# Will this change to a Trainium2 kernel pass its check?

The kernel runs 3 model parts in a row (commandr, nemotron, minicpmd) on the 8 cores of one Trainium2 chip. It is written with Tile and Bass and kept as a source tree under src/, which a build step joins into one file. The check builds it, runs it in the instruction-level simulator with the race detector on, and compares the outputs with a reference. The source before the change passes.

## The change

~~~diff
--- a/src/common/stream.py
+++ b/src/common/stream.py
@@ -51,14 +51,14 @@
             _, a, b = src.shape
             step = max(1, PIECE // (2 * b))
             pieces += [(view[:, i : min(a, i + step), :], src[:, i : min(a, i + step), :]) for i in range(0, a, step)]
-        for i, (view, src) in enumerate(pieces):
-            self._start(f"load_{key}_{i}".replace(".", "_"), tile, view, src)
-    def _start(self, name, tile, view, src):
-        tc, sem, made = self.pg.tc, self.sems[len(self.sections) % SEMS], self.sections
-        with tc.tile_critical(name=name, done={(sem, 16): [tile]}) as section:
-            self.pg.nc.sync.dma_start(out=view, in_=src).then_inc(sem, 16)
-        if len(made) >= self.depth:
-            tc.add_manual_dep(section, made[-self.depth].name, AFTER, reason="pieces in flight")
+        tc, nc, made, sem = self.pg.tc, self.pg.nc, self.sections, self.sems[len(self.sections) % SEMS]
+        with tc.tile_critical(name=f"load_{key}".replace(".", "_"), done={(sem, 16 * len(pieces)): [tile]}) as section:
+            for i, (view, src) in enumerate(pieces):
+                if i >= self.depth:
+                    nc.sync.wait_ge(sem, 16 * (i - self.depth + 1))
+                nc.sync.dma_start(out=view, in_=src).then_inc(sem, 16)
+        if len(made) > 1:
+            tc.add_manual_dep(section, made[-2].name, AFTER, reason="loads in flight")
         if self.gate is not None:
             tc.add_manual_dep(section, self.gate.ins.name, AFTER, reason="loads keep clear of an exchange")
         made.append(section)
~~~

## Review

The change replaces one critical section per piece with one section per load in src/common/stream.py. Which semaphores, depth and gate does this file set, and what pieces can one load hold?

~~~text
$ cat -n src/common/stream.py | sed -n '1,75p'
1	from concourse import mybir
2	from src.common.base import BF, P
3	SEMS = 16
4	PIECE = 4096
5	AFTER = mybir.DependencyInfo(mybir.DependencyClass.Sync, mybir.DependencyReason.DATA)
6	class Stream:
7	    def __init__(self, pg, size, depth):
8	        self.pg, self.size, self.depth = pg, size, depth
9	        self.sems = [pg.tc.alloc_semaphore(f"stream{i}") for i in range(SEMS)]
10	        self.queue, self.open, self.head = [], [], 0
11	        self.views, self.freed, self.sections, self.gate = {}, set(), [], None
12	    def add(self, loads):
13	        self.queue += loads
14	    def pace(self, depth):
15	        self.depth = depth
16	    def hold(self, wait):
17	        self.gate = wait
18	    def _fits(self, size):
19	        if not self.open:
20	            return 0
21	        tail = self.open[0][1]
22	        if self.head > tail:
23	            if self.head + size <= self.size:
24	                return self.head
25	            return 0 if size <= tail else None
26	        return self.head if self.head + size <= tail else None
27	    def pump(self):
28	        while self.queue:
29	            key, parts, *name = self.queue[0]
30	            size = -(-sum(2 * v.shape[1] * v.shape[2] for v in parts) // 32) * 32
31	            if name:
32	                slot = self.pg.sb(name[0], [P, size // 2])
33	            else:
34	                at = self._fits(size)
35	                if at is None:
36	                    return
37	                self.open.append((key, at, at + size))
38	                self.head = at + size
39	                slot = self.pg.arena.at("ring", at, [P, size // 2], BF, "w")
40	            self.queue.pop(0)
41	            views, first = [], 0
42	            for src in parts:
43	                p, a, b = src.shape
44	                views.append(slot[0:p, first : first + a * b].rearrange("p (a b) -> p a b", b=b))
45	                first += a * b
46	            self.fill(key, slot, list(zip(views, parts)))
47	            self.views[key] = views
48	    def fill(self, key, tile, copies):
49	        pieces = []
50	        for view, src in copies:
51	            _, a, b = src.shape
52	            step = max(1, PIECE // (2 * b))
53	            pieces += [(view[:, i : min(a, i + step), :], src[:, i : min(a, i + step), :]) for i in range(0, a, step)]
54	        for i, (view, src) in enumerate(pieces):
55	            self._start(f"load_{key}_{i}".replace(".", "_"), tile, view, src)
56	    def _start(self, name, tile, view, src):
57	        tc, sem, made = self.pg.tc, self.sems[len(self.sections) % SEMS], self.sections
58	        with tc.tile_critical(name=name, done={(sem, 16): [tile]}) as section:
59	            self.pg.nc.sync.dma_start(out=view, in_=src).then_inc(sem, 16)
60	        if len(made) >= self.depth:
61	            tc.add_manual_dep(section, made[-self.depth].name, AFTER, reason="pieces in flight")
62	        if self.gate is not None:
63	            tc.add_manual_dep(section, self.gate.ins.name, AFTER, reason="loads keep clear of an exchange")
64	        made.append(section)
65	    def ready(self, key):
66	        return key in self.views
67	    def take(self, key):
68	        self.pump()
69	        self.pg.spare.until(lambda: self.ready(key))
70	        return self.views[key]
71	    def done(self, key):
72	        self.freed.add(key)
73	        while self.open and self.open[0][0] in self.freed:
74	            self.open.pop(0)
75	        self.pump()
~~~

The file sets 16 semaphores stream0 to stream15, one increment of 16 per section, and pieces of at most 4096 bytes a partition, or of one row where a row is longer; Stream receives depth from elsewhere. Hazards named: the count of 16 times pieces against what a semaphore starts from when reused after 16 sections; the inner wait at 16 times (i - depth + 1) met by other pieces' increments in flight; the sync queue blocked inside a section; an empty or gated load ordered into a cycle. Where does lib/concourse define tile_critical and its done counts?

~~~text
$ grep -rnE 'tile_critical|done_sem|done=|def alloc_semaphore' lib/concourse
(library or docs, not printed)
~~~

The printed lines of stream.py did not show who constructs Stream, sets its depth or sets its gate. Which lines of src/ construct it, and which call pace, hold, fill, tile_critical, wait_ge, sections or _start?

~~~text
$ grep -rnE 'Stream\(|\.pace\(|\.hold\(|\.fill\(|tile_critical|wait_ge|\.sections|_start\(|sem_clear|\.gate' src
src/nemotron/down.py:12:            nc.gpsimd.dma_start(out=both[row : row + 1].rearrange("p q c f -> p q (c f)"), in_=src[8 * i : 8 * i + 8].rearrange("p c f -> p (c f)"))
src/nemotron/layer.py:15:    pg.spare.fill(gaps[0])
src/nemotron/layer.py:17:    pg.spare.fill(gaps[1])
src/nemotron/layer.py:20:    pg.stream.hold(wait)
src/nemotron/layer.py:21:    pg.spare.fill(gaps[2])
src/nemotron/layer.py:33:        pg.spare.fill(2000)
src/nemotron/layer.py:38:    pg.stream.pace(4)
src/nemotron/layer.py:43:    pg.stream.pace(1)
src/nemotron/layer.py:50:    pg.stream.pace(4)
src/nemotron/layer.py:57:    pg.stream.pace(1)
src/nemotron/tables.py:12:                nc.gpsimd.dma_start(out=rows[0:n, HALF * half : HALF * (half + 1)], in_=pg.ins[f"nemotron_{name}"][t : t + n, :])
src/schedule.py:50:        pg.stream = Stream(pg, plan.RING, plan.DEPTH)
src/commandr/angles.py:7:        pg.nc.scalar.dma_start(out=rows[:], in_=pg.ins[f"commandr_{name}"].rearrange("(t p) n -> p t n", p=P))
src/commandr/norm.py:11:            pg.stream.fill(f"c.x{t}_{i}", x, [(x[:].unsqueeze(1), src.unsqueeze(1))])
src/commandr/layer.py:31:    ffn.gate_up(pg, hT, hidT, heads(pg, raw, cosT, sinT, swap, mixT))
src/common/tokens.py:22:    pg.nc.scalar.dma_start(out=out[:], in_=from_core[pg.pid_slice(1), :, :].rearrange("o p t -> (o p) t"))
src/common/rank0.py:26:                    nc.gpsimd.dma_start(out=out, in_=in_)
src/common/stream.py:11:        self.views, self.freed, self.sections, self.gate = {}, set(), [], None
src/common/stream.py:17:        self.gate = wait
src/common/stream.py:46:            self.fill(key, slot, list(zip(views, parts)))
src/common/stream.py:55:            self._start(f"load_{key}_{i}".replace(".", "_"), tile, view, src)
src/common/stream.py:56:    def _start(self, name, tile, view, src):
src/common/stream.py:57:        tc, sem, made = self.pg.tc, self.sems[len(self.sections) % SEMS], self.sections
src/common/stream.py:58:        with tc.tile_critical(name=name, done={(sem, 16): [tile]}) as section:
src/common/stream.py:59:            self.pg.nc.sync.dma_start(out=view, in_=src).then_inc(sem, 16)
src/common/stream.py:62:        if self.gate is not None:
src/common/stream.py:63:            tc.add_manual_dep(section, self.gate.ins.name, AFTER, reason="loads keep clear of an exchange")
src/common/columns.py:8:            pg.nc.scalar.dma_start(out=rows[at : at + k, :], in_=vec.rearrange("(k p) -> k p", p=P))
src/common/store.py:13:    pg.nc.sync.dma_start(out=out[lo:hi, :], in_=full[lo:hi, :], cond=pg.pid == 0)
src/minicpmd/mix.py:14:    pg.stream.hold(meeting.gather((mixT[:], own[:], "R p f -> S p R f", {})))
src/minicpmd/mix.py:15:    pg.spare.fill(5000)
src/minicpmd/mix.py:25:    pg.stream.hold(meeting.gather((every[:], own[:], "R p f -> S p R f", {})))
src/minicpmd/mix.py:26:    pg.spare.fill(5000)
src/minicpmd/query.py:34:    pg.stream.hold(meeting.scatter((got[:], send[:], "R p S x -> S p R x", {})))
src/minicpmd/query.py:35:    pg.spare.fill(5000)
src/minicpmd/layer.py:11:    pg.spare.fill(6000)
src/minicpmd/layer.py:12:    pg.stream.hold(meeting.gather((y[:], first, "R i n -> S (R i) n", {})))
src/minicpmd/layer.py:13:    nc.sync.dma_start(out=pg.outs[1][0:B, :], in_=y[:], cond=pg.pid == 0)
src/minicpmd/layer.py:21:    pg.stream.pace(3)
src/minicpmd/layer.py:24:    pg.stream.pace(1)
(47 lines in all)
~~~

The grep in lib/concourse pointed to tile_rust.pyi, with tile_critical at line 849 and its body facts at 302; the grep in src/ showed pace values 4, 3 and 1, holds in the nemotron and minicpmd layers, and the construction at src/schedule.py line 50. Does tile_critical start its done semaphore from zero at each section, and what may stand in its body?

~~~text
$ cat -n lib/concourse/tile_rust.pyi | sed -n '845,924p'
(library or docs, not printed)
~~~

The grep of src/ gave no count rule. Which pages of docs/ describe the done semaphore of a section, waits inside it, and several DMAs in flight on one semaphore?

~~~text
$ grep -rnE 'done=|done sem|tile_critical|in flight|semaphore race|SemaphoreRace|partial(ly)? |max.*semaphore|wait_ge' docs
(library or docs, not printed)
~~~

The stub at tile_rust.pyi lines 849 to 855 gave signatures, not the count rule. The documentation grep pointed to programming-models/02-tile.md lines 147 to 160 (counts are taken relative to section entry) and engines/05-dma-engines.md line 152 (two DMAs on one semaphore). What are the full terms for done counts, bodies with waits, and reused semaphores?

~~~text
$ cat -n docs/trainium-docs/programming-models/02-tile.md | sed -n '114,172p'
(library or docs, not printed)
~~~

The documentation grep pointed to engines/05-dma-engines.md line 152, which says a threshold for an earlier DMA may be met by part of a later one's increments. Does that page say what the simulator does with such a wait, and which waits are sound?

~~~text
$ cat -n docs/trainium-docs/engines/05-dma-engines.md | sed -n '140,175p'
(library or docs, not printed)
~~~

The printed grep results did not show which message the race detector gives. Which lines of lib/concourse state when the simulator or detector reports a semaphore wait that other increments can meet?

~~~text
$ grep -rnE '[Ss]emaphore race|semaphore_race|SemaphoreRace|sem_race|other increments|ambiguous.*sem|racy' lib/concourse
(library or docs, not printed)
~~~

The lib grep pointed to race_detector.pyi line 42 for the class SemaphoreRace. 02-tile.md closes the reused-count hazard for a semaphore listed in done= and constant wait values, as here: by lines 147 and 157 the values start from the section's entry, and the waits in the body are raised to match; 05-dma-engines.md line 152 says that, with two DMAs in flight on one semaphore, a wait for the earlier one's count can pass before that DMA has fully landed. When does the detector raise SemaphoreRace for increments in flight?

~~~text
$ cat -n lib/concourse/race_detector.pyi | sed -n '1,75p'
(library or docs, not printed)
~~~

The printed lines of stream.py did not show the starting depth or the load shapes. Which values does src/ set for DEPTH and RING, and which lines queue loads with stream.add or rearrange them?

~~~text
$ grep -rnE 'DEPTH|RING|stream\.add|\.add\(|def loads|def weights|loads|^ *(class|D|H|F|B|KV|HD) *=' src
src/nemotron/plan.py:39:def loads(ins):
src/schedule.py:50:        pg.stream = Stream(pg, plan.RING, plan.DEPTH)
src/schedule.py:51:        pg.stream.add(plan.loads(ins))
src/commandr/plan.py:28:def loads(ins):
src/common/stream.py:12:    def add(self, loads):
src/common/stream.py:13:        self.queue += loads
src/common/stream.py:63:            tc.add_manual_dep(section, self.gate.ins.name, AFTER, reason="loads keep clear of an exchange")
src/common/stream.py:72:        self.freed.add(key)
src/minicpmd/plan.py:67:def loads(ins):
src/minicpmd/attention.py:27:def weights(pg, pair, banks, tops, extra):
src/plan.py:5:RING = 104 * 1024
src/plan.py:6:DEPTH = 4
src/plan.py:9:    "ring": (RING, *ALL),
src/plan.py:39:def loads(ins):
src/plan.py:40:    first, second = commandr.loads(ins), nemotron.loads(ins)
src/plan.py:42:    return first[:cut] + second[:1] + first[cut:] + second[1:2] + minicpmd.early(ins) + second[2:] + minicpmd.loads(ins)
src/build.py:29:            out.add(n.name)
src/build.py:36:                out.add(n.id)
src/build.py:38:                out.add(n.name)
src/build.py:90:            top and self.strong.add(home)
src/build.py:96:                top and self.strong.add(home)
src/build.py:176:        seen.add(a)
src/build.py:182:        begun.add(name)
~~~

RING is 104 * 1024 and DEPTH is 4 in src/plan.py lines 5 and 6; race_detector.pyi line 42 gave no rule for SemaphoreRace, so that question stays open. Does any commandr load, the first in the stream by src/plan.py line 42, hold more than 4 pieces, so that the inner wait is issued at depth 4?

~~~text
$ cat -n src/commandr/plan.py | sed -n '1,60p'
1	from src.common.base import P
2	from src.common.stream import k_tiles
3	from src.commandr.config import CHUNK, CHUNKS, FF, FT, HEADS, KT, TILES
4	BUFFERS = {
5	    "c_x": (4096, "c_norm", "c_norm", 6),
6	    "c_xh": (8192, "c_norm", "c_norm", 3),
7	    "c_stats": (192, "c_norm", "c_norm", 2),
8	    "c_small": (8, "c_norm", "c_norm", 24),
9	    "c_hT": (24576, "c_norm", "c_ffn"),
10	    "c_rows": (384, "c_norm", "c_norm", 2),
11	    "c_twice": (768, "c_norm", "c_norm", 2),
12	    "c_cos": (768, "c_norm", "c_ffn"),
13	    "c_sin": (768, "c_norm", "c_ffn"),
14	    "pair_swap": (256, "c_norm", "c_ffn"),
15	    "c_raw": (4608, "c_qkv", "c_ffn"),
16	    "c_qk": (3840, "c_ffn", "c_ffn"),
17	    "c_v": (768, "c_ffn", "c_ffn"),
18	    "c_glu_t": (1536, "c_ffn", "c_ffn", 2),
19	    "c_glu_a": (1536, "c_ffn", "c_ffn", 2),
20	    "c_mixT": (3072, "c_ffn", "n_qkv"),
21	    "c_hidT": (5376, "c_ffn", "n_qkv"),
22	    "c_part": (2048, "c_out", "n_qkv", 5),
23	    "c_xr": (2048, "c_ffn", "n_qkv", 4),
24	    "y0": (1024, "c_out", "end", 3),
25	}
26	BANKS = {"c_flip": (6, 7), "c_qkv": (0, 1, 2, 3, 4, 5), "c_ff": (6, 7, 0), "out_acc": (2, 3, 4, 5, 6, 7)}
27	GROUP = 8
28	def loads(ins):
29	    q, k, v, o, gate, up, down = (ins[f"commandr_w_{n}"] for n in ("q", "k", "v", "o", "gate", "up", "down"))
30	    out = []
31	    for k0 in range(0, KT, GROUP):
32	        out.append((f"c.qkv{k0 // GROUP}", [k_tiles(q, k0, k0 + GROUP, 0, P * HEADS), k_tiles(k, k0, k0 + GROUP, 0, P), k_tiles(v, k0, k0 + GROUP, 0, P)]))
33	    for j in range(0, FT, 2):
34	        cols = (P * j, min(FF, P * (j + 2)))
35	        out += [(f"c.{n}{j // 2}", [k_tiles(w, 0, KT, *cols)]) for n, w in (("gate", gate), ("up", up))]
36	    x = ins["commandr_x"]
37	    for c in range(CHUNKS):
38	        cols = (CHUNK * c, CHUNK * (c + 1))
39	        out.append((f"c.out{c}", [k_tiles(o, 0, HEADS, *cols), k_tiles(down, 0, FT, *cols)]))
40	        out += [(f"c.x{c}{t}", [k_tiles(x, t, t + 1, *cols)], "c_xr") for t in range(TILES)]
41	    return out
~~~

Which lines of docs/ say how the simulator's detector treats a wait value that lies between increments of DMAs in flight, or names SemaphoreRace?

~~~text
$ grep -rnE 'SemaphoreRace|[Rr]ace detector|detector|semaphore.{0,60}(unordered|not ordered|race)' docs
(library or docs, not printed)
~~~

src/commandr/plan.py line 32 gives loads of three parts with 8 k tiles each; HEADS and KT were not read, so piece counts above 4 are not proven. The docs grep did not show the detector's rule for SemaphoreRace, so that question stays open. Does the check report the inner waits as a semaphore race, or accept them?

## Verdict

1. The change puts all pieces of a load in one section on one semaphore. Before, lines 57 to 61 of src/common/stream.py gave each piece its own section, the next of 16 semaphores, and a dependency on the section depth places back.
2. Reused counts: for a semaphore listed in done=, 02-tile.md lines 147 and 157 let the listed values start from the section's entry and raise the constant wait_ge values of the body by what the semaphore had already counted there. This hazard is closed for the totals.
3. Readers of the tile wait for 16 * len(pieces), which needs every piece. No data race was found on these lines.
4. Blocking: the inner wait needs increments of pieces already issued ahead of it on nc.sync. The made[-2] dependency names an earlier section and the gate dependency the wait given to hold, so a cycle is unlikely; the scheduler's order around a gate was not read and stays open.
5. Inner wait: with DEPTH 4 (src/plan.py line 6), piece 4 waits for 16 while pieces 0 to 3 are in flight on that same semaphore. 05-dma-engines.md line 152 says parts of later DMAs' increments can meet such a value. Nothing orders those increments with the wait. At pace 1 the count is exact.
6. At depth 4 the wait is issued only for loads of more than 4 pieces, likely for c.out. The detector's rule was not read and stays open. This risk weighs most and likely comes out as a semaphore race.

Forecast: semaphore race.

## The check

~~~text
tile_stack_commandr_nemotron_minicpmd.py: 47 modules, 1593 lines
E   concourse.bass_interp.WorkerRaceCondition: Worker process crashed during simulation: 1 (exit code 1), 2 (exit code 1), 3 (exit code 1), 4 (exit code 1), 5 (exit code 1), 6 (exit code 1), 7 (exit code 1), 8 (exit code 1)
E   Worker 1 raised bass_rust.SemaphoreRace: SP (I-1180) waits for semaphore $103 stream2 >= 32, which can be met by SP (I-1175) (incremented it to 32) and also by SP (I-1178) (incremented it to 80): on hardware the wait may pass after either.
E   (The other workers' errors are in this exception's `raised`, and on stderr.)
1 failed
~~~

## Finding the cause

The check reported SemaphoreRace on stream2: a wait for 32 that I-1175 (to 32) and I-1178 (to 80) can both meet. Which lines of check.log name stream semaphores, source lines or a second kind of error?

~~~text
$ grep -rnE 'stream[0-9]+|stream\.py|SemaphoreRace|Warning|warning' check.log
30:bass_rust.SemaphoreRace: SP (I-1180) waits for semaphore $103 stream2 >= 32, which can be met by SP (I-1175) (incremented it to 32) and also by SP (I-1178) (incremented it to 80): on hardware the wait may pass after either.
44:bass_rust.SemaphoreRace: SP (I-1180) waits for semaphore $103 stream2 >= 32, which can be met by SP (I-1175) (incremented it to 32) and also by SP (I-1178) (incremented it to 80): on hardware the wait may pass after either.
58:bass_rust.SemaphoreRace: SP (I-1180) waits for semaphore $103 stream2 >= 32, which can be met by SP (I-1175) (incremented it to 32) and also by SP (I-1178) (incremented it to 80): on hardware the wait may pass after either.
72:bass_rust.SemaphoreRace: SP (I-1180) waits for semaphore $103 stream2 >= 32, which can be met by SP (I-1175) (incremented it to 32) and also by SP (I-1178) (incremented it to 80): on hardware the wait may pass after either.
86:bass_rust.SemaphoreRace: SP (I-1180) waits for semaphore $103 stream2 >= 32, which can be met by SP (I-1175) (incremented it to 32) and also by SP (I-1178) (incremented it to 80): on hardware the wait may pass after either.
100:bass_rust.SemaphoreRace: SP (I-1180) waits for semaphore $103 stream2 >= 32, which can be met by SP (I-1175) (incremented it to 32) and also by SP (I-1178) (incremented it to 80): on hardware the wait may pass after either.
114:bass_rust.SemaphoreRace: SP (I-1180) waits for semaphore $103 stream2 >= 32, which can be met by SP (I-1175) (incremented it to 32) and also by SP (I-1178) (incremented it to 80): on hardware the wait may pass after either.
128:bass_rust.SemaphoreRace: SP (I-1180) waits for semaphore $103 stream2 >= 32, which can be met by SP (I-1175) (incremented it to 32) and also by SP (I-1178) (incremented it to 80): on hardware the wait may pass after either.
143:E   Worker 1 raised bass_rust.SemaphoreRace: SP (I-1180) waits for semaphore $103 stream2 >= 32, which can be met by SP (I-1175) (incremented it to 32) and also by SP (I-1178) (incremented it to 80): on hardware the wait may pass after either.
~~~

The error names only SP instructions and stream2, and the total of pieces in a load was not yet read. Which values does src/commandr/config.py set for KT, HEADS and FT?

~~~text
$ grep -rnE = src/commandr/config.py
1:T, D = 384, 4096
2:TILES, KT = 3, 32
3:HEADS, E = 4, 128
4:FF, FT = 896, 7
5:EPS, SCALE = 1e-5, 0.088388348
6:CHUNK, CHUNKS = 1024, 4
~~~

The printed lines did not show how many semaphores the kernel allocates besides the 16 of the stream, or who else uses the stream's. Which lines of src/ allocate semaphores or name sems?

~~~text
$ grep -rnE 'alloc_semaphore|sems|SEMS' src
src/common/rank0.py:31:    with pg.tc.collective(replica_groups=GROUPS, shared_outs=wholes, sems=1, stream=stream) as c:
src/common/rank0.py:32:        send_in(pg, c, c.sems[0], pieces)
src/common/stream.py:3:SEMS = 16
src/common/stream.py:9:        self.sems = [pg.tc.alloc_semaphore(f"stream{i}") for i in range(SEMS)]
src/common/stream.py:54:        tc, nc, made, sem = self.pg.tc, self.pg.nc, self.sections, self.sems[len(self.sections) % SEMS]
src/common/exchange.py:6:        self.c, self.sems = c, list(c.sems)
src/common/exchange.py:8:        recv, total, pulls = self.sems.pop(0), 0, form == "reduce"
src/common/exchange.py:23:        with self.tc.collective(replica_groups=GROUPS, shared_outs=outs, shared_ins=pulled, sems=max(self.slots, 1 + len(also)), stream=stream) as c:
src/minicpmd/ffn.py:45:    send_in(pg, m.c, m.sems.pop(0), [(lambda rank: every[:, rank, :], rows[:], every[:])])
~~~

The earlier grep of src/ showed paces 4 and 1 around the exchanges of src/nemotron/layer.py. Where do those pace calls stand relative to hold, and does any exceed 4?

~~~text
$ cat -n src/nemotron/layer.py | sed -n '8,62p'
8	def prepare(pg, rows):
9	    pg.kept["n_turn"] = (*tables.flip(pg, rows), half_swap(pg, "n_swap", pg.const["ident"][:], HALF))
10	    pg.kept["n_masks"] = tables.masks(pg)
11	def hidden(pg):
12	    return pg.sb("n_hT", [P, 8, KT, PLACES])
13	def spread(pg, meeting, rows, norm, hT, gaps):
14	    own = pg.sb("n_h_own", [P, KT, PLACES])
15	    pg.spare.fill(gaps[0])
16	    xh = layer_norm(pg, rows, EPS)
17	    pg.spare.fill(gaps[1])
18	    flip_rows(pg, own, xh, pg.const[f"nemotron_g_{norm}"], pg.const[f"nemotron_b_{norm}"])
19	    wait = meeting.gather((hT[:].rearrange("p r k i -> p r (k i)"), own[:].rearrange("p k i -> p (k i)"), "R p f -> S p R f", {}))
20	    pg.stream.hold(wait)
21	    pg.spare.fill(gaps[2])
22	def heads(pg, hT, mixT):
23	    qk, v = qkv.project(pg, hT, *pg.kept["n_turn"])
24	    masks = pg.kept["n_masks"]
25	    def at(b):
26	        return slice(*BLOCKS[b])
27	    def put(b, group, acc):
28	        pg.evac.copy(out=mixT[:, group[0] : group[-1] + 1, at(b)], in_=acc)
29	    for _ in attend(
30	        pg, (tuple(range(HEADS)),), [hi - lo for lo, hi in BLOCKS], SCALE,
31	        lambda h, b: qk[:, h, at(b)], lambda b: qk[:, HEADS, at(b)], lambda b: v[b], lambda b: masks[b], put, lambda b: (128, 256)[b],
32	    ):
33	        pg.spare.fill(2000)
34	def run(pg, meeting, y0, hT, between, also):
35	    nc = pg.nc
36	    rows = [(y0[0][:, 0:CHUNKS, :], P), (y0[1][0:64, 0:CHUNKS, :], 64)]
37	    spread(pg, meeting, rows, "a", hT, (6000, 4000, 12000))
38	    pg.stream.pace(4)
39	    mixT = pg.sb("n_mixT", [P, HEADS, T])
40	    heads(pg, hT, mixT)
41	    pg.spare.until(lambda: "y0 done" in pg.kept)
42	    pg.kept["n_out"] = True
43	    pg.stream.pace(1)
44	    d, hT = [pg.sb("n_d", [P, CHUNKS, P]) for _ in range(2)], hidden(pg)
45	    meeting = out.project(pg, mixT, [d[0][:], d[1][0:64]], [hT[:]])
46	    x1 = [pg.sb("n_x1", [P, CHUNKS, P], F32) for _ in range(2)]
47	    for b, (x, n) in enumerate(rows):
48	        nc.vector.tensor_tensor(out=x1[b][0:n], in0=x, in1=d[b][0:n], op=ALU.add)
49	    spread(pg, meeting, [(x1[0][:], P), (x1[1][0:64], 64)], "m", hT, (6000, 4000, 9000))
50	    pg.stream.pace(4)
51	    both = down.residual(pg, x1[0])
52	    between()
53	    hidT = pg.sb("n_hidT", [P, FT, T])
54	    ffn.up(pg, hT, hidT)
55	    y1 = [pg.sb("y1", [P, CHUNKS, P]) for _ in range(2)]
56	    first = pg.sb("y1_first", [4, CHUNKS, 1024])
57	    pg.stream.pace(1)
58	    meeting = down.first(pg, hidT, both, first[:], also())
59	    pg.kept["n_hidT"] = (hidT, x1, y1)
60	    return y1, first[:].rearrange("p c f -> p (c f)"), meeting
~~~

src/commandr/config.py gives 4 heads, 32 k tiles and 1024 columns a chunk, so c.out loads have 2 + 4 = 6 pieces; the greps show SEMS used in src/common/stream.py alone, and paces of at most 4. The pace calls stand after the hold in spread or before a new exchange. Does one semaphore per piece in flight clear the report?

The message names an SP wait for stream2 >= 32 that I-1175 (to 32) and I-1178 (to 80) can both meet. The changed section starts all pieces of a load on one semaphore and, from piece index depth on, calls wait_ge(sem, 16 * (i - depth + 1)). With DEPTH 4 in src/plan.py line 6 the four pieces before that wait are in flight together. The values 32 and 80 fit a count of 16 at entry, likely left by an earlier one-piece load on stream2, with four pieces adding up to 32, 48, 64 and 80. Parts of several DMAs can make up the first 16, so the wait proves no piece finished. A load of 6 pieces is c.out: 4 / 2 from o plus 4 from down (src/commandr/plan.py line 39, PIECE 4096). The patch gives each piece in flight its own semaphore.

~~~diff
--- a/src/common/stream.py
+++ b/src/common/stream.py
@@ -1,6 +1,7 @@
 from concourse import mybir
 from src.common.base import BF, P
 SEMS = 16
+LANES = 4
 PIECE = 4096
 AFTER = mybir.DependencyInfo(mybir.DependencyClass.Sync, mybir.DependencyReason.DATA)
 class Stream:
@@ -51,12 +52,15 @@
             _, a, b = src.shape
             step = max(1, PIECE // (2 * b))
             pieces += [(view[:, i : min(a, i + step), :], src[:, i : min(a, i + step), :]) for i in range(0, a, step)]
-        tc, nc, made, sem = self.pg.tc, self.pg.nc, self.sections, self.sems[len(self.sections) % SEMS]
-        with tc.tile_critical(name=f"load_{key}".replace(".", "_"), done={(sem, 16 * len(pieces)): [tile]}) as section:
+        tc, nc, made, depth = self.pg.tc, self.pg.nc, self.sections, min(self.depth, LANES)
+        base = LANES * len(made) % SEMS
+        lanes = self.sems[base : base + min(depth, len(pieces))]
+        done = {(sem, 16 * len(pieces[lane::depth])): [tile] for lane, sem in enumerate(lanes)}
+        with tc.tile_critical(name=f"load_{key}".replace(".", "_"), done=done) as section:
             for i, (view, src) in enumerate(pieces):
-                if i >= self.depth:
-                    nc.sync.wait_ge(sem, 16 * (i - self.depth + 1))
-                nc.sync.dma_start(out=view, in_=src).then_inc(sem, 16)
+                if i >= depth:
+                    nc.sync.wait_ge(lanes[i % depth], 16 * (i // depth))
+                nc.sync.dma_start(out=view, in_=src).then_inc(lanes[i % depth], 16)
         if len(made) > 1:
             tc.add_manual_dep(section, made[-2].name, AFTER, reason="loads in flight")
         if self.gate is not None:
~~~

The check likely passes. Each inner wait names a semaphore on which one piece of the section is in flight, so its value has one origin. Readers wait for the totals of all lanes. The remaining risk is the scheduler's order of the longer sections around an exchange, which was not shown by the first run.

~~~text
tile_stack_commandr_nemotron_minicpmd.py: 47 modules, 1597 lines
Relative error of output 0 in the simulator: 4.643e-03
Relative error of output 1 in the simulator: 8.159e-03
Relative error of output 2 in the simulator: 9.229e-03
1 passed
~~~

The fix was run again with one part left out at a time (lines of the changed kernel):
- src/common/stream.py:4: needed; without it: E   NameError: name 'LANES' is not defined
- src/common/stream.py:54: needed; without it: E   NameError: name 'depth' is not defined
- src/common/stream.py:57: needed; without it: E   NameError: name 'sem' is not defined

## Why

In src/common/stream.py, the changed fill started all pieces of a load on one semaphore and let nc.sync wait for 16 * (i - depth + 1) with up to depth pieces in flight, so later pieces' increments could help to reach that value. The run raised SemaphoreRace: SP's wait for stream2 >= 32 could be met by I-1175 (to 32) and by I-1178 (to 80). The message names no load, and no run isolates one. With up to four semaphores per load and each inner wait on its piece's own lane, the check passed; the runs with a line left out ended in NameErrors and isolate nothing. An intermediate wait on a semaphore shared by several pieces in flight failed, while one section per piece without an inner wait, and one piece in flight per semaphore within a section, both passed.

Read before the verdict: src/common/stream.py:1-75, lib/concourse/tile_rust.pyi:845-924, docs/trainium-docs/programming-models/02-tile.md:114-172, docs/trainium-docs/engines/05-dma-engines.md:140-175, lib/concourse/race_detector.pyi:1-75, src/commandr/plan.py:1-60.
